# Will this change to a Trainium2 kernel pass its check?

The kernel runs 4 model parts in a row (deberta, fastc, griffin, zamba) on the 8 cores of one Trainium2 chip. It is written with Tile and Bass and kept as a source tree under src/, which a build step joins into one file. The check builds it, runs it in the instruction-level simulator with the race detector on, and compares the outputs with a reference. The source before the change passes.

## The change

~~~diff
--- a/src/common/kit.py
+++ b/src/common/kit.py
@@ -2,6 +2,7 @@
 from src.common.exchange import Window
 BF, F32 = mybir.dt.bfloat16, mybir.dt.float32
 AF, ALU = mybir.ActivationFunctionType, mybir.AluOpType
+ROOT = AF.Abs_reciprocal_sqrt
 ds = bass.ds
 class Kit:
     def __init__(self, tc, ins, outs):
--- a/src/common/norms.py
+++ b/src/common/norms.py
@@ -1,16 +1,19 @@
 from src.common import warm
 from src.common.arena import Span
-from src.common.kit import AF, ALU, F32
+from src.common.kit import AF, ALU, F32, ROOT
 CHUNK = 256
 WARM_BANK, WARM = 3, 9
 def spans(first, last):
     return [Span("ln_stats", 24 * 3, first, last, copies=2), Span("ln_mv", 8, first, last, copies=2), Span("ln_rstd", 4, first, last, copies=2)]
-def rstd_of(k, var, n, eps, scale=1.0):
+def rstd_of(k, var, n, eps, scale=1.0, on_act=True):
     nc, r = k.nc, k.sb("ln_rstd", [128, 1], F32)
-    nc.vector.tensor_scalar(out=r[:n], in0=var, scalar1=scale, scalar2=eps, op0=ALU.mult, op1=ALU.add)
-    nc.gpsimd.tensor_tensor(out=r[:n], in0=r[:n], in1=k["neghalf"][:n], op=ALU.pow)
+    if on_act:
+        nc.scalar.activation(out=r[:n], in_=var, func=ROOT, bias=k[f"eps{eps}"][:n], scale=scale)
+    else:
+        nc.vector.tensor_scalar(out=r[:n], in0=var, scalar1=scale, scalar2=eps, op0=ALU.mult, op1=ALU.add)
+        nc.gpsimd.tensor_tensor(out=r[:n], in0=r[:n], in1=k["neghalf"][:n], op=ALU.pow)
     return r[:n]
-def layer_stats(k, x, eps, parts=(), add=None, dummies=WARM, jobs=0):
+def layer_stats(k, x, eps, parts=(), add=None, dummies=WARM, jobs=0, on_act=True):
     k.idle(jobs, True)
     warm.keep(k, WARM_BANK, dummies)
     n, width = x.shape
@@ -22,7 +25,7 @@
         for at in range(lo, hi, CHUNK):
             k.nc.vector.bn_stats(out=st[:n, at // CHUNK, :], in_=x[:, at : at + CHUNK])
     k.nc.vector.bn_aggr(out=mv[:n], in_=st[:n].rearrange("p a b -> p (a b)"))
-    return mv[:n, 0:1], rstd_of(k, mv[:n, 1:2], n, eps)
+    return mv[:n, 0:1], rstd_of(k, mv[:n, 1:2], n, eps, on_act=on_act)
 def normalize(k, out, x, mean, rstd):
     k.nc.vector.tensor_scalar(out=out, in0=x, scalar1=mean, scalar2=rstd, op0=ALU.subtract, op1=ALU.mult)
 def affine(k, out, between, x, mean, rstd, gain, bias):
--- a/src/common/rms.py
+++ b/src/common/rms.py
@@ -1,6 +1,5 @@
 from src.common.arena import Span
-from src.common.kit import AF, ALU, BF, F32
-ROOT = AF.Abs_reciprocal_sqrt
+from src.common.kit import AF, ALU, BF, F32, ROOT
 def spans(prefix, n, first, last, factors=1, wide=1, sums=1):
     return [Span(f"{prefix}_sq", 2 * n * wide, first, last, copies=2), Span(f"{prefix}_ss", 4 * n, first, last, copies=sums),
             Span(f"{prefix}_rms", 4 * n // 128, first, last, copies=sums), Span(f"{prefix}_rb", 4 * n, first, last, copies=factors)]
--- a/src/deberta/mlp.py
+++ b/src/deberta/mlp.py
@@ -1,5 +1,5 @@
 from src.common import norms
-from src.common.kit import AF, F32
+from src.common.kit import AF, F32, ROOT
 from src.common.matmul import pieces
 from src.common.mlp import CHUNK, Block, feed_forward
 from src.deberta.config import D, EPS, KD, KF, NEXT, OWN
@@ -10,8 +10,7 @@
     def up(kt, c):
         return k.stream.get(f"d_up{c // 2}")[:, kt, c % 2 * CHUNK : (c % 2 + 1) * CHUNK]
     block = Block("d_up", up, [k.stream.get(f"d_up{i}") for i in range(3)], lambda m: k.stream.get(f"d_down{m // 8}")[:, m % 8, :], KD, KF, AF.Gelu_apprx_tanh, k["d_bups"], (k["d_ba"], k["d_bdown"]))
-    feed_forward(k, block, parts, hT, hid, (2, 3, 6), (4, 5), between)
-    k.table(AF.Silu)
+    feed_forward(k, block, parts, hT, hid, (2, 3, 6), (4, 5), lambda: (k.table(ROOT), between()))
     k.stream.advance("d.end")
     y, n, y0 = k.sb("d_y2", [OWN, D], F32), k.sb("d_n2", [OWN, D], F32), k.sb("y0", [OWN, D])
     meanwhile()
--- a/src/deberta/output.py
+++ b/src/deberta/output.py
@@ -1,6 +1,6 @@
 from src.common import norms
 from src.common.arena import Banks
-from src.common.kit import ALU, F32, ds
+from src.common.kit import AF, ALU, F32, ds
 from src.common.matmul import narrow, pieces
 from src.deberta.config import D, EPS, KD, OWN
 def run(k):
@@ -18,5 +18,6 @@
     hT = k.sb("d_hT", [128, KD, OWN])
     cols = k["d_cols_"]
     norms.turn_affine(k, Banks(k, [4, 5]), n[:], hT, lambda i: cols.at("ga", i), lambda i: cols.at("ba", i))
+    k.table(AF.Gelu_apprx_tanh)
     nc.vector.tensor_tensor(out=k.sb("d_x1", [OWN, D], F32)[:], in0=n[:], in1=k["d_ga"][:], op=ALU.mult)
 
--- a/src/fastc/attention.py
+++ b/src/fastc/attention.py
@@ -26,9 +26,6 @@
         nc.gpsimd.tensor_copy(out=out[(slice(None), *dst)], in_=out[(slice(None), *src)])
     k.window.post("mix", out[:].rearrange("p s t -> p (s t)"), rearrange="R (a b) (S t) -> S (R b) a t", sizes={"b": RUN})
     k.stream.advance("f.out", k["f_mixr"][0:1, 0, 0:16])
-    nc.gpsimd.tensor_copy(out=k.sb("tick", [1, 16])[:], in_=k["f_mixr"][0:1, 0, 0:16])
-    k.window.deliver(k["y0"][:])
-    k.stream.start_aside("g_yu")
     k.table(AF.Sigmoid)
     warm.keep(k, 3, 14)
 
--- a/src/fastc/conv.py
+++ b/src/fastc/conv.py
@@ -6,7 +6,9 @@
 def gated(k):
     nc, cols, w = k.nc, k["f_cols_"], k.stream.get("f_pw1")
     n, hT = k.sb("f_n", [WIN, D]), k.sb("f_hT", [128, KD, WIN])
-    mean, rstd = norms.layer_stats(k, k["f_x2"][:], EPS, dummies=11)
+    mean, rstd = norms.layer_stats(k, k["f_x2"][:], EPS, dummies=11, on_act=False)
+    k.window.deliver(k["y0"][:])
+    k.stream.start_aside("g_yu")
     norms.normalize(k, n[:], k["f_x2"][:], mean, rstd)
     norms.turn_affine(k, Banks(k, [4, 5]), n[:], hT, lambda f: cols.at("g_c", f), lambda f: cols.at("b_c", f), order=k["f_perm"][:])
     sig, uT = k.sb("f_sig", [128, KD, WIN], F32), k.sb("f_uT", [128, KD, WIN])
@@ -27,12 +29,11 @@
 def run(k):
     nc, cols = k.nc, k["f_cols_"]
     uT = gated(k)
-    k.stream.start_aside("g_ri")
     ps = k.ps(0, [128, D], F32)
     for f in range(KD):
         accumulate(nc, ps[:OWN, f * 128 : (f + 1) * 128], [(uT[:, f, j : j + OWN], k["f_diag"][:, j, f, :]) for j in range(TAPS)])
     n, sT = k.sb("f_n", [OWN, D]), k.sb("f_sT", [128, KD, OWN])
-    mean, rstd = norms.layer_stats(k, ps[:OWN], EPS)
+    mean, rstd = norms.layer_stats(k, ps[:OWN], EPS, on_act=False)
     banks = Banks(k, [4, 5])
     for lo in range(0, KD, 2):
         def silu(_, turned, lo=lo):
--- a/src/fastc/ffn.py
+++ b/src/fastc/ffn.py
@@ -4,14 +4,14 @@
 from src.common.matmul import pieces
 from src.common.mlp import CHUNK, Block, feed_forward
 from src.fastc.config import D, EPS, KD, KF, OWN
-def block(k, i, x, row, out, between, meanwhile=None, jobs=0, dummies=0):
+def block(k, i, x, row, out, between, meanwhile, jobs=0, dummies=0, on_act=True):
     nc, cols = k.nc, k["f_cols_"]
     n, hT, hid = k.sb("f_n", [OWN, D]), k.sb("f_hT", [128, KD, OWN]), k.sb(f"f_hid{i}", [128, KF, OWN])
-    mean, rstd = norms.layer_stats(k, x, EPS, dummies=dummies, jobs=jobs)
+    mean, rstd = norms.layer_stats(k, x, EPS, dummies=dummies, jobs=jobs, on_act=on_act)
     norms.normalize(k, n[:], x, mean, rstd)
     norms.turn_affine(k, Banks(k, [4, 5]), n[:], hT, lambda f: cols.at(f"g_f{i}", f), lambda f: cols.at(f"b_f{i}", f))
-    if meanwhile:
-        meanwhile()
+    k.table(AF.Silu)
+    meanwhile()
     parts = pieces(k, (0,), OWN, D)
     def up(kt, c):
         return k.stream.get(f"f_up{i}{c // 2}")[:, kt, c % 2 * CHUNK : (c % 2 + 1) * CHUNK]
@@ -21,5 +21,5 @@
 def first(k, between, meanwhile):
     block(k, 1, k["y0"][:, :D], k["f_bf1"], k.sb("f_x1", [128, D], F32)[:OWN], between, meanwhile, dummies=4)
 def second(k, between):
-    block(k, 2, k["f_x3"][:], k["f_bf2"], k.sb("f_x4", [OWN, D], F32)[:], between, jobs=4)
+    block(k, 2, k["f_x3"][:], k["f_bf2"], k.sb("f_x4", [OWN, D], F32)[:], between, lambda: k.stream.start_aside("g_ri"), jobs=4, on_act=False)
 
--- a/src/fastc/qkv.py
+++ b/src/fastc/qkv.py
@@ -1,6 +1,6 @@
 from src.common import norms, warm
 from src.common.arena import Banks
-from src.common.kit import ALU, F32, ds
+from src.common.kit import AF, ALU, F32, ds
 from src.common.matmul import accumulate
 from src.common.softmax import Job
 from src.common.stream import Bundle
@@ -51,6 +51,7 @@
     return Job(0, groups, out=[("act", lambda: k.nc.scalar.copy(out=va[:], in_=ps[:, : 6 * HD].rearrange("p (t e) -> p t e", t=6)))])
 def run(k, meanwhile):
     gather(k)
+    k.table(AF.Exp)
     edges(k)
     prepare(k)
     meanwhile()
--- a/src/griffin/inproj.py
+++ b/src/griffin/inproj.py
@@ -15,7 +15,6 @@
     norms.turn(k, Banks(k, [6]), y1[:], KB, evac)
     k.window.post("h", y1T[:].rearrange("p k t j -> p k (t j)"), repeat="R p k f -> S p k (R f)")
     nc.scalar.activation(out=sq[:], in_=y1[:], func=AF.Square, accum_out=ss[:OWN, 0:1])
-    k.idle(3, True)
     rstd = norms.rstd_of(k, ss[:OWN, 0:1], OWN, EPS, 1.0 / BLOCK)
     ps, row = k.ps(7, [128, OWN], F32), k.sb("g_row", [1, OWN], F32)
     nc.tensor.matmul(ps[:1], lhsT=rstd, rhs=k["ident32"][:OWN, :OWN], start=True, stop=True)
--- a/src/schedule.py
+++ b/src/schedule.py
@@ -1,8 +1,8 @@
 from contextlib import ExitStack
-from src.common import consts, export, mlp, rms, warm
+from src.common import consts, export, mlp, warm
 from src.common.arena import Arena, Banks
 from src.common.counts import CountSets
-from src.common.kit import AF, Kit
+from src.common.kit import AF, ROOT, Kit
 from src.common.stream import Stream
 from src.deberta import attention as d_attention
 from src.deberta import inputs as d_inputs
@@ -44,6 +44,7 @@
 def build_griffin(k):
     k["g_cols_"].build(k, 4)
     g_inputs.build(k)
+    k.table(ROOT)
 def build_zamba(k):
     k["z_cols_"].build(k, 6)
     z_inputs.build(k)
@@ -52,7 +53,7 @@
     d_qkv.first(k)
     d_attention.run(k)
     k.rank("scalar")
-    k.table(AF.Gelu_apprx_tanh)
+    k.table(ROOT)
     f_inputs.patterns(k)
     f_inputs.spread_tables(k)
     d_output.run(k)
@@ -76,18 +77,17 @@
     z_inputs.fold_weights(k)
     k.t["y1_root"] = y1 = export.rows(k, 1, 96, 512)
     g_inproj.expect(k, y1)
-    f_ffn.second(k, lambda: g_inputs.fold_weights(k))
+    f_ffn.second(k, lambda: (g_inputs.fold_weights(k), k.table(ROOT)))
     f_tail.run(k)
 def griffin(k):
     g_inproj.gather(k)
     g_inproj.prepare(k)
     z_inputs.build_rest(k)
-    k.idle(9, True)
-    warm.keep(k, 4, 3)
+    k.idle(12, True)
     g_inproj.residual(k)
+    parts = [g_inproj.project(k, half) for half in range(2)]
     k.window.deliver(k["y1"][:])
     export.store(k, 1, k["y1_root"])
-    parts = [g_inproj.project(k, half) for half in range(2)]
     k.idle(4)
     g_channels.expect(k, **z_inproj.destinations(k))
     k.table(AF.Exp)
@@ -96,7 +96,7 @@
     for send in sends[0]:
         send()
     sends.append(g_recurrent.scan(k, 1, sums[1], *parts[1]))
-    k.table(rms.ROOT)
+    k.table(ROOT)
     warm.keep(k, 3, 8)
     g_output.send_squares(k, 0, g_output.project(k, 0, 10))
     for send in sends[1]:
@@ -107,7 +107,7 @@
     squares = []
     hiddens[0].gated(lambda: squares.append(g_output.project(k, 1, 0)))
     g_output.send_squares(k, 1, squares[0])
-    k.table(rms.ROOT)
+    k.table(ROOT)
     hiddens[0].down()
     hiddens[1].norm()
 def zamba(k):
@@ -115,7 +115,7 @@
     last = k["g_hiddens"][1]
     last.product(0, 0)
     last.gated(lambda: None)
-    k.table(rms.ROOT)
+    k.table(ROOT)
     z_inproj.prepare(k)
     g_mlp.finish(k, 0)
     z_inproj.gather(k)
@@ -145,7 +145,7 @@
     z_output.project(k, 0, mixes[0][1])
     for t in range(2):
         z_output.send_squares(k, t, squares[t])
-    k.table(rms.ROOT)
+    k.table(ROOT)
     z_output.project(k, 1, mixes[1][1])
     k.window.deliver(g_mlp.rows(k, 1)[:], 1)
     export.store(k, 2, y2[1], 256)
--- a/src/zamba/inputs.py
+++ b/src/zamba/inputs.py
@@ -30,6 +30,9 @@
 def build(k):
     cols = k["z_cols_"]
     gains(k, "z_gains", 2 * KB, lambda i: cols.at("g_a", i))
+    neg = k.sb("z_negA", [HEADS, 1], F32)
+    k.nc.scalar.activation(out=neg[:], in_=cols.at("a_log"), func=AF.Exp)
+    k.nc.vector.tensor_scalar(out=neg[:], in0=neg[:], scalar1=-1.0, scalar2=None, op0=ALU.mult)
 def build_rest(k):
     nc, cols = k.nc, k["z_cols_"]
     nc.vector.tensor_copy(out=k.sb("z_skip", [128, HEADS], F32)[:], in_=k["z_skip16"][:])
@@ -37,9 +40,6 @@
     diag = k.sb("z_diag", [128, TILES, TAPS, 128])
     for i in range(TILES):
         diagonals(k, diag[:, i], 128, lambda j: cols.at(f"taps{i}", j), 0.5)
-    neg = k.sb("z_negA", [HEADS, 1], F32)
-    nc.scalar.activation(out=neg[:], in_=cols.at("a_log"), func=AF.Exp)
-    nc.vector.tensor_scalar(out=neg[:], in0=neg[:], scalar1=-1.0, scalar2=None, op0=ALU.mult)
 def fold_weights(k):
     wf = k.sb("z_wf", [128, KB, COLS])
     def part(at, n):
--- a/src/zamba/plan.py
+++ b/src/zamba/plan.py
@@ -10,7 +10,7 @@
     out = [
         s("z_h", KB * ROW, "g.proj", "z.ssd"), s("z_ss8", 2 * ROW, "g.proj", "z.proj"), s("z_x", 2 * ROW, "z.proj", "z.out"), s("z_wf", KB * COLS * 2, "f.ffn2", "z.ssd"), s("z_gains", 2 * KB * 256, "f.qkv", "g.out"),
         s("z_diag", TAPS * TILES * 256, "g.in", "z.conv"), s("z_mask", 256, "d.end", "z.ssd"), s("z_sel", HEADS * 256, "d.end", "z.ssd"), s("z_run3", ROW, "d.end", "z.ssd"), s("z_dskip", HEADS * 256, "g.in", "z.ssd"), s("z_one", 4 * TOKENS, "d.end", "z.ssd"),
-        s("z_negA", 4, "g.in", "z.ssd"), s("z_skip", 4 * HEADS, "g.in"), s("z_dtw", 2 * KB * HEADS * 2, "d.mlp", "z.in"), s("z_skip16", 2 * HEADS, "d.out", "g.in"),
+        s("z_negA", 4, "f.qkv", "z.ssd"), s("z_skip", 4 * HEADS, "g.in"), s("z_dtw", 2 * KB * HEADS * 2, "d.mlp", "z.in"), s("z_skip16", 2 * HEADS, "d.out", "g.in"),
         s("z_gz", 2 * HEADS * ROW, "z.conv", "z.ssd"), s("z_gzo", 2 * HEADS * ROW, "z.conv", "z.ssd"), s("z_t", 2 * ROW, "z.conv", copies=3), s("z_th", 2 * ROW, "z.conv", copies=3), s("z_ct", 2 * ROW, "z.proj", "z.conv", copies=3), s("z_rest", 2 * ROW, "z.proj", "z.conv"), s("z_mid", ROW, "z.proj", "z.conv"), s("z_u", TILES * (TOKENS + PAD + 1) * 2, "z.in", "z.conv"),
         s("z_uc", TILES * ROW, "z.proj", "z.ssd"), s("z_dt", 2 * ROW, "z.proj", "z.ssd", copies=4), s("z_run", 64, "z.proj", "z.ssd"),
         s("z_G", 384 * 2, "z.conv", "z.ssd"), s("z_fade", HEADS * 384 * 2, "z.conv", "z.ssd"), s("z_link", HEADS * 384 * 2, "z.conv", "z.ssd"),
~~~

## Review

The diff moves window.deliver of y0 from src/fastc/attention.py to src/fastc/conv.py, drops the copy into tile tick, and moves deliver of y1 behind g_inproj.project. Which lines in src define and use deliver, expect, post, start_aside and tick?

~~~text
$ grep -rnE 'deliver\(|expect\(|\.post\(|start_aside|"tick"|def collect|\.take\(|export\.|def table|def idle' src
src/griffin/output.py:14:    k.window.post(f"hall{half}", x1g[:], repeat="R p t -> S p R t")
src/griffin/output.py:17:    k.window.post(f"ss{half}", rms.add_squares(k, "g", 7, sq)[:], repeat="R p t -> S (R p) t")
src/griffin/inproj.py:8:def expect(k, root):
src/griffin/inproj.py:16:    k.window.post("h", y1T[:].rearrange("p k t j -> p k (t j)"), repeat="R p k f -> S p k (R f)")
src/griffin/inproj.py:23:    k.window.post("rs", row[:], repeat="R p t -> S p (R t)")
src/griffin/inproj.py:43:        ps = banks.take([128, HALF], F32)
src/griffin/inproj.py:55:        ps = conv.take([128, HALF], F32)
src/griffin/mlp.py:13:        ps = self.ps[m, up] = self.banks.take([128, HALF], F32)
src/griffin/mlp.py:42:        k.window.post(f"got{self.half}", part[:], rearrange="R p S t -> S p R t")
src/griffin/channels.py:9:def expect(k, **more):
src/griffin/channels.py:16:    k.window.post(f"{key}_main{half}", tile[:], repeat="R p t -> S p R t")
src/griffin/channels.py:18:    k.window.post(f"{key}_extra{half}", tile[:EXT], repeat="R (g p) t -> S (R p) g t", sizes={"p": PART})
src/deberta/inputs.py:40:        ps = banks.take([128, KD, 128], BF)
src/deberta/attention.py:32:        k.window.post(f"mix{i}", out[:].rearrange("p u q -> p (u q)"), rearrange="R p (S t) -> S p R t")
src/deberta/qkv.py:27:        ps = banks.take([128, Q], F32)
src/deberta/qkv.py:30:    ps = banks.take([128, Q], F32)
src/schedule.py:65:    y0 = export.rows(k, 0, 96, 768)
src/schedule.py:66:    f_qkv.expect(k, y0)
src/schedule.py:73:    export.store(k, 0, y0)
src/schedule.py:77:    k.t["y1_root"] = y1 = export.rows(k, 1, 96, 512)
src/schedule.py:78:    g_inproj.expect(k, y1)
src/schedule.py:88:    k.window.deliver(k["y1"][:])
src/schedule.py:89:    export.store(k, 1, k["y1_root"])
src/schedule.py:92:    g_channels.expect(k, **z_inproj.destinations(k))
src/schedule.py:114:    y2, y3 = [export.columns(k, 2, 2, 128, half) for half in range(2)], [export.tile(k, "y3_all", 256) for _ in range(2)]
src/schedule.py:129:            z_output.expect(k, *y2, *y3)
src/schedule.py:131:            k.window.deliver(g_mlp.rows(k, 0)[:])
src/schedule.py:132:            export.store(k, 2, y2[0])
src/schedule.py:150:    k.window.deliver(g_mlp.rows(k, 1)[:], 1)
src/schedule.py:151:    export.store(k, 2, y2[1], 256)
src/schedule.py:154:        k.window.deliver(z_output.finish(k, t)[:], 2 + t)
src/schedule.py:155:        export.store(k, 3, y3[t], 128 * t)
src/common/kit.py:23:    def table(self, func):
src/common/kit.py:27:    def idle(self, count, act_only=False):
src/common/stream.py:34:            tick = self.kit.sb("tick", [1, 16], after.dtype)
src/common/stream.py:39:    def start_aside(self, name):
src/common/mlp.py:22:    counts, done = k.counts.take(), {}
src/common/consts.py:6:    return [Span("ident", 256, first, last), Span("ident32", 512, first, last), Span("ones", 256, first, last), Span("neghalf", 4, first, last), Span("spare", 4, first, last), Span("ones8", 512, first, last), Span("ones32", 512, first, last), Span("tick", 64, first, last, copies=2), Span("pick", 
src/common/matmul.py:10:        ps = banks.take([128, n], F32)
src/common/exchange.py:28:    def deliver(self, src, i=0):
(62 lines in all)
~~~

The grep showed export.store(k, 0, y0) at src/schedule.py:73 and store of y1 at line 89, the latter right behind the deliver at line 88. Where does line 73 stand against the attention and conv calls, between which deliver of y0 moves?

~~~text
$ cat -n src/schedule.py | sed -n '18,97p'
18	from src.fastc import output as f_output
19	from src.fastc import plan as f_plan
20	from src.fastc import qkv as f_qkv
21	from src.fastc import tail as f_tail
22	from src.fastc.config import STAGES as F_STAGES
23	from src.griffin import channels as g_channels
24	from src.griffin import inproj as g_inproj
25	from src.griffin import inputs as g_inputs
26	from src.griffin import mlp as g_mlp
27	from src.griffin import output as g_output
28	from src.griffin import plan as g_plan
29	from src.griffin import recurrent as g_recurrent
30	from src.griffin.config import STAGES as G_STAGES
31	from src.zamba import inproj as z_inproj
32	from src.zamba import inputs as z_inputs
33	from src.zamba import output as z_output
34	from src.zamba import plan as z_plan
35	from src.zamba import ssd as z_ssd
36	from src.zamba.config import STAGES as Z_STAGES
37	STAGES = D_STAGES + F_STAGES + G_STAGES + Z_STAGES
38	def load_inputs(k):
39	    d_inputs.load(k)
40	    f_inputs.load(k)
41	def load_later_inputs(k):
42	    g_inputs.load(k)
43	    z_inputs.load(k)
44	def build_griffin(k):
45	    k["g_cols_"].build(k, 4)
46	    g_inputs.build(k)
47	def build_zamba(k):
48	    k["z_cols_"].build(k, 6)
49	    z_inputs.build(k)
50	def deberta(k):
51	    d_inputs.turn_x(k)
52	    d_qkv.first(k)
53	    d_attention.run(k)
54	    k.rank("scalar")
55	    k.table(AF.Gelu_apprx_tanh)
56	    f_inputs.patterns(k)
57	    f_inputs.spread_tables(k)
58	    d_output.run(k)
59	    def behind_up():
60	        z_inputs.load_steps(k)
61	        f_inputs.build(k)
62	        load_later_inputs(k)
63	    return d_mlp.run(k, behind_up, lambda: f_inputs.turn(k))
64	def fastc(k, rest):
65	    y0 = export.rows(k, 0, 96, 768)
66	    f_qkv.expect(k, y0)
67	    def behind_norm():
68	        rest()
69	        z_inputs.patterns(k)
70	    f_ffn.first(k, lambda: build_griffin(k), behind_norm)
71	    f_qkv.run(k, lambda: build_zamba(k))
72	    f_attention.run(k)
73	    export.store(k, 0, y0)
74	    f_output.run(k)
75	    f_conv.run(k)
76	    z_inputs.fold_weights(k)
77	    k.t["y1_root"] = y1 = export.rows(k, 1, 96, 512)
78	    g_inproj.expect(k, y1)
79	    f_ffn.second(k, lambda: g_inputs.fold_weights(k))
80	    f_tail.run(k)
81	def griffin(k):
82	    g_inproj.gather(k)
83	    g_inproj.prepare(k)
84	    z_inputs.build_rest(k)
85	    k.idle(9, True)
86	    warm.keep(k, 4, 3)
87	    g_inproj.residual(k)
88	    k.window.deliver(k["y1"][:])
89	    export.store(k, 1, k["y1_root"])
90	    parts = [g_inproj.project(k, half) for half in range(2)]
91	    k.idle(4)
92	    g_channels.expect(k, **z_inproj.destinations(k))
93	    k.table(AF.Exp)
94	    sums = [g_recurrent.gates(k, half, banks) for half, banks in enumerate(((0, 1, 2), (3, 6, 7)))]
95	    sends = [g_recurrent.scan(k, half, sums[half], *parts[half]) for half in range(1)]
96	    for send in sends[0]:
97	        send()
~~~

The grep placed deliver at src/common/exchange.py:28, and the diff moves two calls of it. What does deliver send, on which queue, and which semaphores or state tie it to expect and to the store that follows?

~~~text
$ cat -n src/common/exchange.py | sed -n '1,60p'
1	from concourse import mybir
2	from concourse.libnrt import PhysicalAddress, get_dma_mask_from_physical, logical_to_physical_core_id
3	CORES = 8
4	GROUPS = [list(range(CORES))]
5	ROOT_ENGINES = 4
6	def route_to_root(arm):
7	    rank = arm.logical % CORES
8	    root = logical_to_physical_core_id(arm.logical - rank, arm.node_id_4, trn_type="TRN2")
9	    free = get_dma_mask_from_physical(arm.pa.phys, root)
10	    usable = [e for e in range(16) if free >> e & 1]
11	    first = rank * ROOT_ENGINES
12	    mask = sum(1 << usable[(first + i) % len(usable)] for i in range(ROOT_ENGINES))
13	    return rank, PhysicalAddress.from_phys(root), mask
14	class Part:
15	    def __init__(self, buf, place, src=None):
16	        self.buf, self.place, self.src = buf, place, src
17	class Window:
18	    def __init__(self, kit, dsts, roots=()):
19	        self.kit, self.dsts, self.roots = kit, dsts, roots
20	        outs = [*dsts.values()] + [root.buf for root in roots]
21	        self.block = kit.tc.collective(replica_groups=GROUPS, shared_outs=outs, sems=len(outs))
22	        self.cc = self.block.__enter__()
23	        self.sems = dict(zip([*dsts, *range(len(roots))], self.cc.sems))
24	    def post(self, name, src, **pattern):
25	        cc, dst, sem = self.cc, self.dsts[name], self.sems[name]
26	        inc = cc.remote_dma_broadcast_einops(dst, src, remote_sem=sem, **pattern)
27	        cc.wait_inc(sem, inc, acquire=[dst])
28	    def deliver(self, src, i=0):
29	        cc, root, sem = self.cc, self.roots[i], self.sems[i]
30	        for arm in self.kit.tc.SwitchCoreId([mybir.EngineType.Pool]):
31	            rank, pa, mask = route_to_root(arm)
32	            cc.remote_dma(root.place(rank), src, remote_sem=sem, pid=pa.pnc, routing_id=pa.rid, dma_engine_mask=mask)
33	            if rank == 0:
34	                cc.wait_inc(sem, CORES * ROOT_ENGINES, acquire=[root.buf])
35	    def close(self):
36	        self.block.__exit__(None, None, None)
~~~

deliver (exchange.py:28-34) issues the remote_dma and, for rank 0, wait_inc acquiring root.buf; schedule.py:73 stores y0 after f_attention.run and before f_conv.run, where deliver now lies. What does export.store do with that buffer, and does it run before any acquire?

~~~text
$ cat -n src/common/export.py | sed -n '1,40p'
1	from src.common.exchange import CORES, Part
2	from src.common.kit import BF
3	def rows(k, index, n, f):
4	    buf = k.nc.dram_tensor(f"root_out{index}", [CORES * n, f], BF)[:, :]
5	    return Part(buf, lambda r: buf[r * n : (r + 1) * n, :])
6	def columns(k, index, a, f, part=0):
7	    buf = k.nc.dram_tensor(f"root_out{index}_{part}", [a * 128, CORES * f], BF)[:, :]
8	    parts = buf.rearrange("(a p) f -> p a f", p=128)
9	    return Part(buf, lambda r: parts[:, :, r * f : (r + 1) * f])
10	def tile(k, name, f):
11	    buf = k.sb(name, [128, CORES * f], BF)[:]
12	    return Part(buf, lambda r: buf[:, r * f : (r + 1) * f])
13	def store(k, index, part, first=0):
14	    n = part.buf.shape[0]
15	    k.nc.sync.dma_start(out=k.outs[index][first : first + n, :], in_=part.buf, cond=k.rank("sync") < 1)
~~~

Those lines set the order at schedule.py:73 and 75: the store of y0 is emitted before the moved deliver in conv. Which lib code decides how a wait_inc with acquire marks a buffer written, and what a read emitted before it meets?

~~~text
$ grep -rnE 'acquire|def wait_inc|shared_outs|def collective' lib/concourse
(library or docs, not printed)
~~~

export.py:15 is a sync dma_start whose in_ is the DRAM tensor root_out0 and cond is rank below 1, so the changed order reads it ahead of the acquire. The grep pointed to quad_alltoall.py:747-757 for wait_inc; what does it record for acquire, and what does remote_dma record nearby?

~~~text
$ cat -n lib/concourse/kernels/custom_comms/quad_alltoall.py | sed -n '700,778p'
(library or docs, not printed)
~~~

The store of y0 has no acquire of root_out0 ahead of it in program order. Which lines of the simulator decide whether a read of a DRAM tensor with unwritten bytes is reported, and whether a remote write against such a read is reported as a race?

~~~text
$ grep -rnE 'uninit|race_detect|RaceDetect|data race|Data race' lib/concourse/bass_interp.py
(library or docs, not printed)
~~~

The lines read at quad_alltoall.py:747-760 are the wait of a subclass and pass acquire as synchronizes; they do not show the base form or what remote_dma records, left open. The moved deliver uses k.window: where is it replaced or closed?

~~~text
$ grep -rnE 'Window\(|window|close\(|y0|add_stage|root_out' src
src/griffin/output.py:14:    k.window.post(f"hall{half}", x1g[:], repeat="R p t -> S p R t")
src/griffin/output.py:17:    k.window.post(f"ss{half}", rms.add_squares(k, "g", 7, sq)[:], repeat="R p t -> S (R p) t")
src/griffin/inproj.py:16:    k.window.post("h", y1T[:].rearrange("p k t j -> p k (t j)"), repeat="R p k f -> S p k (R f)")
src/griffin/inproj.py:23:    k.window.post("rs", row[:], repeat="R p t -> S p (R t)")
src/griffin/mlp.py:42:        k.window.post(f"got{self.half}", part[:], rearrange="R p S t -> S p R t")
src/griffin/channels.py:16:    k.window.post(f"{key}_main{half}", tile[:], repeat="R p t -> S p R t")
src/griffin/channels.py:18:    k.window.post(f"{key}_extra{half}", tile[:EXT], repeat="R (g p) t -> S (R p) g t", sizes={"p": PART})
src/deberta/mlp.py:16:    y, n, y0 = k.sb("d_y2", [OWN, D], F32), k.sb("d_n2", [OWN, D], F32), k.sb("y0", [OWN, D])
src/deberta/mlp.py:20:        norms.affine(k, y0[:, lo:hi], n[:, lo:hi], y[:, lo:hi], mean, rstd, k["d_gm"][:, lo:hi], k["d_bm"][:, lo:hi])
src/deberta/plan.py:19:        Span("d_y2", D * 4, "d.end", "f.ffn1"), Span("d_n2", D * 4, "d.end", "f.ffn1"), Span("y0", D * 2, "d.end", "f.out"),
src/deberta/attention.py:32:        k.window.post(f"mix{i}", out[:].rearrange("p u q -> p (u q)"), rearrange="R p (S t) -> S p R t")
src/schedule.py:65:    y0 = export.rows(k, 0, 96, 768)
src/schedule.py:66:    f_qkv.expect(k, y0)
src/schedule.py:73:    export.store(k, 0, y0)
src/schedule.py:88:    k.window.deliver(k["y1"][:])
src/schedule.py:131:            k.window.deliver(g_mlp.rows(k, 0)[:])
src/schedule.py:150:    k.window.deliver(g_mlp.rows(k, 1)[:], 1)
src/schedule.py:154:        k.window.deliver(z_output.finish(k, t)[:], 2 + t)
src/schedule.py:156:    k.window.close()
src/common/kit.py:12:        self.arena = self.stream = self.window = self.counts = None
src/common/kit.py:31:        if self.window:
src/common/kit.py:32:            self.window.close()
src/common/kit.py:33:        self.window = Window(self, dsts, roots)
src/common/export.py:4:    buf = k.nc.dram_tensor(f"root_out{index}", [CORES * n, f], BF)[:, :]
src/common/export.py:7:    buf = k.nc.dram_tensor(f"root_out{index}_{part}", [a * 128, CORES * f], BF)[:, :]
src/common/exchange.py:35:    def close(self):
src/fastc/inputs.py:18:def window_order(k):
src/fastc/inputs.py:37:    window_order(k)
src/fastc/attention.py:27:    k.window.post("mix", out[:].rearrange("p s t -> p (s t)"), rearrange="R (a b) (S t) -> S (R b) a t", sizes={"b": RUN})
src/fastc/attention.py:30:    k.window.deliver(k["y0"][:])
src/fastc/ffn.py:22:    block(k, 1, k["y0"][:, :D], k["f_bf1"], k.sb("f_x1", [128, D], F32)[:OWN], between, meanwhile, dummies=4)
src/fastc/qkv.py:19:    k.window.post("hall", hT, repeat="R p k f -> S p k (R f)")
src/fastc/qkv.py:22:        k.window.post(name, k["f_x1"][row : row + EDGE], repeat="R p f -> S (R p) f")
src/zamba/output.py:21:    k.window.post(f"got{t}", part[:], rearrange="R p S f -> S p R f")
src/zamba/output.py:23:    k.window.post(f"ss{t}", rms.add_squares(k, "zo", 6 + t, sq)[:], repeat="R p t -> S (R p) t")
src/zamba/inproj.py:11:    k.window.post("z_h", own, repeat="R p t -> S p R t")
src/zamba/inproj.py:12:    k.window.post("z_ss", rms.add_squares(k, "z", 7, rms.squares(k, "z", own, True))[:], repeat="R p t -> S (R p) t")
~~~

The grep of bass_interp.py listed detector hooks but not the rule for unwritten DRAM or for remote writes against earlier reads. Which lines of race_detector.py state the remote DMA write rule and how DRAM accesses are tracked?

~~~text
$ grep -rnE 'DRAM|remote_dma|remote DMA|dram' lib/concourse/race_detector.py
(library or docs, not printed)
~~~

The grep closed nothing on DRAM tracking: race_detector.py:28 only names remote_dma fields. src/deberta/plan.py:19 places y0 until f.out, so the later deliver may read it after that stage. Where does the stream advance past f.out, and which Spans start at f.conv?

~~~text
$ grep -rnE 'advance\("f\.|"f\.(conv|out)"|^STAGES|def advance|self\.arena|deliver|export\.store|class Arena' src
src/griffin/config.py:10:STAGES = ["g.in", "g.proj", "g.gate", "g.scan", "g.out", "g.mlp", "g.down", "g.end"]
src/griffin/plan.py:53:        Load("g_yu", [128, KD, 2 * CH], lambda: channels("w_y", "w_u"), "f.out", "f.ffn2", aside=True),
src/griffin/plan.py:54:        whole("g_gate", [128, KD, HID], tiles("w_mgate"), "f.out", "g.end"), whole("g_up", [128, KD, HID], tiles("w_mup"), "f.out", "g.end"),
src/griffin/plan.py:55:        whole("g_down", [128, MH, D], tiles("w_mdown"), "f.out", "z.in"), whole("g_wo", [128, KR, 128], tiles("w_o"), "f.out", "g.mlp"),
src/griffin/plan.py:56:        Load("g_ri", [128, KR, 2 * CH], lambda: channels("w_r", "w_i"), "f.conv", "g.gate", aside=True),
src/deberta/config.py:10:STAGES = ["d.in", "d.qkv", "d.attn", "d.out", "d.mlp", "d.end"]
src/deberta/plan.py:19:        Span("d_y2", D * 4, "d.end", "f.ffn1"), Span("d_n2", D * 4, "d.end", "f.ffn1"), Span("y0", D * 2, "d.end", "f.out"),
src/schedule.py:37:STAGES = D_STAGES + F_STAGES + G_STAGES + Z_STAGES
src/schedule.py:73:    export.store(k, 0, y0)
src/schedule.py:88:    k.window.deliver(k["y1"][:])
src/schedule.py:89:    export.store(k, 1, k["y1_root"])
src/schedule.py:131:            k.window.deliver(g_mlp.rows(k, 0)[:])
src/schedule.py:132:            export.store(k, 2, y2[0])
src/schedule.py:150:    k.window.deliver(g_mlp.rows(k, 1)[:], 1)
src/schedule.py:151:    export.store(k, 2, y2[1], 256)
src/schedule.py:154:        k.window.deliver(z_output.finish(k, t)[:], 2 + t)
src/schedule.py:155:        export.store(k, 3, y3[t], 128 * t)
src/common/kit.py:12:        self.arena = self.stream = self.window = self.counts = None
src/common/kit.py:18:        tile = self.arena.sb(name, shape, dtype)
src/common/kit.py:22:        return self.arena.ps(bank, shape, dtype)
src/common/arena.py:45:class Arena:
src/common/stream.py:32:    def advance(self, stage, after=None, count=99, queue=None):
src/common/exchange.py:28:    def deliver(self, src, i=0):
src/fastc/config.py:7:STAGES = ["f.ffn1", "f.qkv", "f.attn", "f.out", "f.conv", "f.ffn2", "f.end"]
src/fastc/plan.py:13:        s("f_x1", D * 4, "f.ffn1", "f.out"),
src/fastc/plan.py:16:        s("f_sign", 8, "d.out", "d.end"), s("f_mask", 40, "d.out", "f.conv"), s("f_side", 8, "d.out", "f.conv"),
src/fastc/plan.py:17:        s("f_perm", WIN * 2, "d.out", "f.conv"), s("f_diag", TAPS * KD * 256, "d.mlp", "f.conv"),
src/fastc/plan.py:19:        s("f_va", 6 * HD * 2, "f.qkv", "f.attn"), s("f_mix", 8 * WIN * 2, "f.attn", "f.out"), s("f_mixr", HD // RUN * WIN * 2, "f.ffn1", "f.out"),
src/fastc/plan.py:20:        s("f_x2", D * 4, "f.out", "f.ffn2"), s("f_sig", KD * WIN * 4, "f.conv"), s("f_uT", KD * WIN * 2, "f.conv"),
src/fastc/plan.py:21:        s("f_sT", KD * OWN * 2, "f.conv"), s("f_cv", D * 4, "f.conv"), s("f_x3", D * 4, "f.conv", "f.end"),
src/fastc/plan.py:55:        Load("f_qkv", [128, KD, c], pieces, "d.mlp", "f.attn"), Load("f_wo", [128, HD // RUN, D], wo, "d.mlp", "f.out", whole=True),
src/fastc/plan.py:56:        whole("f_pw1", [128, KD, 1024], tiles("w_pw1"), "d.mlp", "f.conv"), whole("f_pw2", [128, KD, D], tiles("w_pw2"), "d.mlp", "f.conv"),
src/fastc/attention.py:28:    k.stream.advance("f.out", k["f_mixr"][0:1, 0, 0:16])
src/fastc/attention.py:30:    k.window.deliver(k["y0"][:])
src/fastc/qkv.py:57:    k.stream.advance("f.qkv", k["f_hall"][0:1, 0, 0:16])
src/zamba/config.py:10:STAGES = ["z.in", "z.proj", "z.conv", "z.ssd", "z.out", "z.end"]
src/zamba/plan.py:37:        Load("z_z", [128, 2 * KB, CH], [((every,) * 3, z)], "f.out", "g.out"),
~~~

The grep showed y0 ending at f.out and f_sig, f_uT beginning at f.conv; no later literal f. advance was printed, and the arena's treatment of ends is unread. In src/fastc/plan.py, do f_n and f_hT, which gated allocates ahead of the moved deliver, begin after y0 ends?

~~~text
$ cat -n src/fastc/plan.py | sed -n '6,28p'
6	GAINS = {"gout": "g_out", "bout": "b_out"}
7	ROWS = {"bf1": "b_f1down", "bo": "b_o", "bpw2": "b_pw2", "bf2": "b_f2down"}
8	def spans():
9	    s = Span
10	    out = [
11	        s("f_n", D * 2, "f.ffn1", "f.end", copies=2), s("f_hT", KD * WIN * 2, "f.ffn1", "f.end", copies=2),
12	        s("f_bup1", FF // 4 * 2, "d.in", "f.ffn1"), s("f_bup2", FF // 4 * 2, "d.in", "f.ffn2"), s("f_hid1", KF * OWN * 2, "f.ffn1"), s("f_hid2", KF * OWN * 2, "f.ffn2"),
13	        s("f_x1", D * 4, "f.ffn1", "f.out"),
14	        s("f_hall", KD * TOKENS * 2, "f.ffn1", "f.attn"),
15	        s("f_cs", 6 * 32 * 2, "d.in", "d.out", copies=2), s("f_cs4", 6 * 128 * 2, "d.out", "d.end", copies=2), s("f_C", TOKENS * 2, "d.end", "f.qkv"), s("f_S", TOKENS * 2, "d.end", "f.qkv"),
16	        s("f_sign", 8, "d.out", "d.end"), s("f_mask", 40, "d.out", "f.conv"), s("f_side", 8, "d.out", "f.conv"),
17	        s("f_perm", WIN * 2, "d.out", "f.conv"), s("f_diag", TAPS * KD * 256, "d.mlp", "f.conv"),
18	        s("f_rot", 384 * 4, "f.qkv", copies=4), s("f_qT", TOKENS, "f.qkv", "f.attn", copies=2), s("f_kT", TOKENS * 2, "f.qkv", "f.attn"),
19	        s("f_va", 6 * HD * 2, "f.qkv", "f.attn"), s("f_mix", 8 * WIN * 2, "f.attn", "f.out"), s("f_mixr", HD // RUN * WIN * 2, "f.ffn1", "f.out"),
20	        s("f_x2", D * 4, "f.out", "f.ffn2"), s("f_sig", KD * WIN * 4, "f.conv"), s("f_uT", KD * WIN * 2, "f.conv"),
21	        s("f_sT", KD * OWN * 2, "f.conv"), s("f_cv", D * 4, "f.conv"), s("f_x3", D * 4, "f.conv", "f.end"),
22	        s("f_x4", D * 4, "f.end"), s("f_n5", D * 4, "f.end"), s("y1", D * 2, "f.end", "g.end"),
23	    ]
24	    out += vectors.spans("f", {n: D for n in GAINS} | {"rows1": len(ROWS) * D}, "d.in", "f.end")
25	    out += Columns.spans("f_cols", 87, "d.in", "d.end", "f.end")
26	    return out + softmax.spans("f.attn", "f.attn", 384) + norms.spans("f.ffn1", "f.end")
27	def columns(ins):
28	    def v(name):
~~~

f_n and f_hT begin at f.ffn1 and end at f.end, so they coexist with y0; arena.py stays unread. The store at schedule.py:73 before deliver remains the heavy risk. In integration.py, which the earlier grep pointed to at line 7088, what orders a read of a shared_outs buffer emitted before its wait_inc acquire?

~~~text
$ grep -rnE 'acquire|shared_out|peers may|may write|unordered|race' lib/concourse/kernels/custom_comms/integration.py
(library or docs, not printed)
~~~

The integration.py lines printed show no rule for a shared_outs read ahead of its acquire, so the library's report on it stays unread. What weighs is the order at schedule.py:73-75 against the deliver moved into conv; does the run report it as unordered accesses to root_out0?

## Verdict

1. The change moves window.deliver of y0 from src/fastc/attention.py:30 into gated in src/fastc/conv.py, called by f_conv.run at src/schedule.py:75. The store of y0 stays at schedule.py:73, after f_attention.run.
2. exchange.py:32 makes each core write its rows of root_out0 on the root; line 34 traces, for rank 0, a wait_inc with acquire=[root.buf]. export.py:15 then reads that whole buffer by a sync dma_start, cond rank below 1. Before the change the deliver, and so the acquire, preceded the store.
3. Now the store is emitted first. No semaphore in the lines read makes a peer's write wait for the root's read, and no acquire precedes that read. The risk likely fires: remote writes and the store touch root_out0 unordered. The data would also be stale, but the race detector likely reports first. The library rule for unwritten DRAM was not read, so NaN or wrong values stay possible.
4. For y1 the diff moves deliver and store together, deliver first, so this fault does not repeat.
5. Lifetime: y0 ends at f.out (deberta/plan.py:19). f_n, f_hT and norms spans begin at f.ffn1 and f_x2 at f.out (fastc/plan.py:11, 20, 26), so they coexist with y0; f_sig and f_uT come after the deliver in the diff. arena.py was not read, so this is open but light.
6. The activation tables, PSUM banks, z_negA and stream moves were not followed and stay open.

Forecast: data race.

## The check

~~~text
tile_stack_deberta_fastc_griffin_zamba.py: 50 modules, 2043 lines
E   concourse.bass_interp.WorkerRaceCondition: Worker process crashed during simulation: 1 (exit code 1)
E   Worker 1 raised bass_rust.RaceCondition: Multi-core race on root_out0: prior op issued by core 0, current op issued by core 0 (detected on core 0)
E   READ(root_out0) without proper synchronization with prior op WRITE(root_out0) that updates collective_6_88 to 4, but this READ only waited on collective_6_88 >= 0. The current op is SDMA packets on HWDGE queue of SP (qSPDynamicHW) engines 0,1,2,3,4,5,6,7,8,9,10,11,12,13,14,15 (#193 on engine 0).
E   Prior Instruction I-2007 :  PL RemoteDMAHostgenTriggerAnt wait:S[monotonic_255]>=R[Pool_monotonic_255_cnt] out=[dt.bfloat16@root_out0_set:[[1, 1], [1, 73728]]] in=[dt.bfloat16@y0_0_1304_set:[[768, 96], [1, 768]]] local_sem_update=SyncUpdate(sync_type='semaphore', id=161, ant_name='DMAHOSTGEN0_88', update_mode='sem-add-imm', update_value=4, update_reg=None) dma_engine_masks=[15] alu_ops=[0] n_srcs=[1] n_dsts=[1] dst_core_ids=[4] dst_routing_ids=[0] dst_write_sems=[142] dst_write_sem_names=['collective_6_88'] src_core_ids=[256] src_read_sems=[256] src_read_sem_names=['']  layer=timed_kernel
E   Current Instruction I-1971 :  SP DMACopy out=[dt.bfloat16@out_0_set:R[SP_tmp_12076][[18432, 32], [1, 18432]], R64[SP_bcreg1_lo:SP_bcreg1_hi]] in=[dt.bfloat16@root_out0_set:[[18432, 32], [1, 18432]], R64[SP_bcreg1_lo:SP_bcreg1_hi]] queue=qSPDynamicHW mode=Copy oob_is_err=False cce_op=AluOpType.bypass single_packet=False ant_dge_precooked=False  update:S[DMAHW1_88]+=16 layer=timed_kernel
E   Prior WRITE AP: PhysicalAccessPattern(ap=[[1, 1], [1, 73728]], offset=0, dtype=dt.bfloat16, dynamic_ap_info=None, memref='root_out0', memsetref='root_out0_set', shape_register=None, bass_ap=None)
E   Current READ AP: PhysicalAccessPattern(ap=[[18432, 32], [1, 18432]], offset=0, dtype=dt.bfloat16, dynamic_ap_info=None, memref='root_out0', memsetref='root_out0_set', shape_register=None, bass_ap=None)
E   Shadow view of prior WRITE:1343
E   Shadow view of current READ:1521
E   Prior Instruction Traceback:
E     File "test_sim_stack_deberta_fastc_griffin_zamba.py", line 1161, in test_tile_stack_deberta_fastc_griffin_zamba
E       _rtest()
E     File "test_sim_stack_deberta_fastc_griffin_zamba.py", line 867, in test_tile_stack_deberta_fastc_griffin_zamba
E       _ret = tile_stack_deberta_fastc_griffin_zamba_kernel(tc, ins, outs)
E     File "src/main.py:9, in tile_stack_deberta_fastc_griffin_zamba_kernel
E       schedule__run(tc, ins, outs)
E     File "src/schedule.py:167, in schedule__run
E       schedule__fastc(k, schedule__deberta(k))
E     File "src/schedule.py:76, in schedule__fastc
E       fastc_conv__run(k)
E     File "src/fastc/conv.py:31, in fastc_conv__run
E       uT = fastc_conv__gated(k)
E     File "src/fastc/conv.py:10, in fastc_conv__gated
E       k.window.deliver(k["y0"][:])
E     File "src/common/exchange.py:32, in deliver
E       cc.remote_dma(root.place(rank), src, remote_sem=sem, pid=pa.pnc, routing_id=pa.rid, dma_engine_mask=mask)
E     File "concourse/tile.py", line 1128, in remote_dma
E   Current Instruction Traceback:
E     File "test_sim_stack_deberta_fastc_griffin_zamba.py", line 1161, in test_tile_stack_deberta_fastc_griffin_zamba
E       _rtest()
E     File "test_sim_stack_deberta_fastc_griffin_zamba.py", line 867, in test_tile_stack_deberta_fastc_griffin_zamba
E       _ret = tile_stack_deberta_fastc_griffin_zamba_kernel(tc, ins, outs)
E     File "src/main.py:9, in tile_stack_deberta_fastc_griffin_zamba_kernel
E       schedule__run(tc, ins, outs)
E     File "src/schedule.py:167, in schedule__run
E       schedule__fastc(k, schedule__deberta(k))
E     File "src/schedule.py:74, in schedule__fastc
E       common_export__store(k, 0, y0)
E     File "src/common/export.py:15, in common_export__store
E       k.nc.sync.dma_start(out=k.outs[index][first : first + n, :], in_=part.buf, cond=k.rank("sync") < 1)
E   caused by RuntimeError: in instruction I-1971: OpDebugInfo(OpDebugInfoData { op_name: None, tensorizer_id: None, filename: Some("tile_stack_deberta_fastc_griffin_zamba.py"), lineno: Some(339), bass_funcname: Some("common_export__store"), kernel_name: Some("test_tile_stack_deberta_fastc_griffin_zamba:timed_kernel"), 
1 failed
~~~

## Finding the cause

The race detector named READ I-1971, the store at schedule.py:74, against WRITE I-2007, the deliver in gated, so the order risk fired. Does the changed schedule still have the window of y0 open between f_conv.run and g_inproj.expect, where the store could go?

~~~text
$ cat -n src/schedule.py | sed -n '60,100p'
60	    def behind_up():
61	        z_inputs.load_steps(k)
62	        f_inputs.build(k)
63	        load_later_inputs(k)
64	    return d_mlp.run(k, behind_up, lambda: f_inputs.turn(k))
65	def fastc(k, rest):
66	    y0 = export.rows(k, 0, 96, 768)
67	    f_qkv.expect(k, y0)
68	    def behind_norm():
69	        rest()
70	        z_inputs.patterns(k)
71	    f_ffn.first(k, lambda: build_griffin(k), behind_norm)
72	    f_qkv.run(k, lambda: build_zamba(k))
73	    f_attention.run(k)
74	    export.store(k, 0, y0)
75	    f_output.run(k)
76	    f_conv.run(k)
77	    z_inputs.fold_weights(k)
78	    k.t["y1_root"] = y1 = export.rows(k, 1, 96, 512)
79	    g_inproj.expect(k, y1)
80	    f_ffn.second(k, lambda: (g_inputs.fold_weights(k), k.table(ROOT)))
81	    f_tail.run(k)
82	def griffin(k):
83	    g_inproj.gather(k)
84	    g_inproj.prepare(k)
85	    z_inputs.build_rest(k)
86	    k.idle(12, True)
87	    g_inproj.residual(k)
88	    parts = [g_inproj.project(k, half) for half in range(2)]
89	    k.window.deliver(k["y1"][:])
90	    export.store(k, 1, k["y1_root"])
91	    k.idle(4)
92	    g_channels.expect(k, **z_inproj.destinations(k))
93	    k.table(AF.Exp)
94	    sums = [g_recurrent.gates(k, half, banks) for half, banks in enumerate(((0, 1, 2), (3, 6, 7)))]
95	    sends = [g_recurrent.scan(k, half, sums[half], *parts[half]) for half in range(1)]
96	    for send in sends[0]:
97	        send()
98	    sends.append(g_recurrent.scan(k, 1, sums[1], *parts[1]))
99	    k.table(ROOT)
100	    warm.keep(k, 3, 8)
~~~

The message shows the store is a DMACopy on the SP queue. A later store will wait for arrivals on that queue, so what stands there matters: on which queues do start_aside and advance in src/common/stream.py, the first on lines that the diff moves and the second on lines it leaves in place, issue their loads?

~~~text
$ cat -n src/common/stream.py | sed -n '1,60p'
1	from src.common.arena import Span
2	from src.common.kit import BF
3	SEMAPHORES = 16
4	PIECE_BYTES = 2048
5	DMA_DONE = 16
6	class Load:
7	    def __init__(self, name, shape, pieces, when, until, urgent=False, whole=False, aside=False):
8	        self.aside = aside
9	        self.name, self.shape, self.when, self.until, self.urgent, self.nbytes = name, shape, when, until, urgent, 2
10	        for d in shape[1:]:
11	            self.nbytes *= d
12	        self.given = pieces if callable(pieces) else lambda: pieces
13	        self.whole = whole
14	    @property
15	    def pieces(self):
16	        return self.given() if self.whole else [p for piece in self.given() for p in split(*piece)]
17	    def span(self):
18	        return Span("w_" + self.name, self.nbytes, self.when, self.until)
19	def split(where, src):
20	    tiles = src.shape[1]
21	    step = max(1, PIECE_BYTES // (2 * src.shape[2]))
22	    first = where[1].start or 0
23	    for lo in range(0, tiles, step):
24	        hi = min(tiles, lo + step)
25	        yield (where[0], slice(first + lo, first + hi), *where[2:]), src[:, lo:hi, :]
26	class Stream:
27	    def __init__(self, kit, loads, stages):
28	        self.kit, self.tiles, self.turn = kit, {}, 0
29	        self.loads = sorted((load for load in loads if not load.aside), key=lambda load: (stages.index(load.when), not load.urgent))
30	        self.aside = {load.name: load for load in loads if load.aside}
31	        self.sems = [kit.tc.alloc_semaphore(f"ring{i}") for i in range(SEMAPHORES)]
32	    def advance(self, stage, after=None, count=99, queue=None):
33	        if after is not None:
34	            tick = self.kit.sb("tick", [1, 16], after.dtype)
35	            self.kit.nc.sync.dma_start(out=tick[:, : after.shape[-1]], in_=after)
36	        while self.loads and self.loads[0].when == stage and count:
37	            self.start(self.loads.pop(0), queue or self.kit.nc.sync)
38	            count -= 1
39	    def start_aside(self, name):
40	        self.start(self.aside[name], self.kit.nc.gpsimd, self.kit.tc.alloc_semaphore("aside_" + name))
41	    def start(self, load, queue, sem=None):
42	        k = self.kit
43	        if sem is None:
44	            sem = self.sems[self.turn % SEMAPHORES]
45	            self.turn += 1
46	        tile, pieces = k.sb("w_" + load.name, load.shape, BF), load.pieces
47	        self.tiles[load.name] = tile
48	        with k.tc.tile_critical(name="load_" + load.name, done={(sem, DMA_DONE * len(pieces)): [tile]}):
49	            for where, src in pieces:
50	                queue.dma_start(out=tile[where], in_=src).then_inc(sem, DMA_DONE)
51	    def get(self, name):
52	        return self.tiles[name]
53	class Bundle:
54	    def __init__(self, kit, name, queue=None):
55	        self.kit, self.name, self.queue, self.moves = kit, name, queue or kit.nc.sync, []
56	    def dma_start(self, *, out, in_):
57	        self.moves.append((out, in_))
58	    def start(self, *sources):
59	        tc = self.kit.tc
60	        sem = tc.alloc_semaphore(self.name)
~~~

The deliver frame in the message reads y0_0_1304 from conv.py:10, while y0's span ends at f.out and arena.py was left unread. How does the arena treat a span's end, so that a later read of y0 would find its own bytes?

~~~text
$ cat -n src/common/arena.py | sed -n '1,79p'
1	import random
2	from concourse import bass
3	SBUF_BYTES = 192 * 1024
4	BANK_BYTES = 2048
5	BANKS = 8
6	ALIGN = 32
7	TRIES = 400
8	class Span:
9	    def __init__(self, name, nbytes, first, last=None, copies=1):
10	        self.name, self.first, self.last, self.copies = name, first, last or first, copies
11	        self.nbytes = -(-nbytes // ALIGN) * ALIGN
12	def lay_out(spans, stages):
13	    at = {s: i for i, s in enumerate(stages)}
14	    named = {}
15	    for s in spans:
16	        one = named.setdefault(s.name, (s.nbytes, s.copies, []))
17	        assert one[:2] == (s.nbytes, s.copies) and at[s.first] <= at[s.last], s.name
18	        one[2].append((at[s.first], at[s.last]))
19	    def size(item):
20	        return item[1][0] * item[1][1]
21	    def life(item):
22	        return sum(b - a + 1 for a, b in item[1][2])
23	    seed = random.Random(1)
24	    for _ in range(TRIES):
25	        by_size, by_life, noise = seed.uniform(0.5, 2.5), seed.uniform(0, 3), seed.uniform(0, 1)
26	        order = sorted(named.items(), key=lambda x: -(size(x) ** by_size) * life(x) ** by_life * seed.uniform(1 - noise / 2, 1 + noise))
27	        plan, peak = place(order)
28	        if peak <= SBUF_BYTES:
29	            return plan
30	    use = [sum(size(item) for item in named.items() if any(a <= i <= b for a, b in item[1][2])) // 1024 for i in range(len(stages))]
31	    raise AssertionError(f"no plan fits: KB used by stage are {dict(zip(stages, use))}")
32	def place(items):
33	    placed, plan = [], {}
34	    for name, (nbytes, copies, lives) in items:
35	        size = nbytes * copies
36	        busy = sorted((o, o + n) for o, n, other in placed if any(x <= b and a <= y for a, b in lives for x, y in other))
37	        off = 0
38	        for lo, hi in busy:
39	            if off + size <= lo:
40	                break
41	            off = max(off, hi)
42	        placed.append((off, size, lives))
43	        plan[name] = (off, nbytes, copies)
44	    return plan, max(o + n for o, n, _ in placed)
45	class Arena:
46	    def __init__(self, tc, stack, spans, stages):
47	        self.plan = lay_out(spans, stages)
48	        self.turn = {}
49	        self.sbuf = stack.enter_context(tc.tile_pool(name="arena", bufs=1))
50	        self.psum = stack.enter_context(tc.tile_pool(name="banks", bufs=1, space=bass.MemoryType.PSUM))
51	    def sb(self, name, shape, dtype):
52	        off, nbytes, copies = self.plan[name]
53	        i = self.turn.get(name, 0)
54	        self.turn[name] = i + 1
55	        return self.sbuf.tile(shape, dtype, name=f"{name}_{i}", tag=f"{name}_{i}", offset=off + nbytes * (i % copies))
56	    def ps(self, bank, shape, dtype):
57	        i = self.turn["bank"] = self.turn.get("bank", 0) + 1
58	        return self.psum.tile(shape, dtype, name=f"ps{i}", tag=f"ps{i}", offset=bank * BANK_BYTES)
59	class Banks:
60	    def __init__(self, kit, banks, width=1):
61	        self.kit, self.banks, self.width, self.i = kit, banks, width, 0
62	    def take(self, shape, dtype):
63	        bank = self.banks[self.i % len(self.banks)]
64	        self.i += 1
65	        return self.kit.ps(bank, shape, dtype)
~~~

The message places the deliver at conv.py:10 in gated. Which tiles does conv allocate ahead of and behind that deliver, and does any tile starting at f.conv come ahead of it?

~~~text
$ cat -n src/fastc/conv.py | sed -n '1,55p'
1	from src.common import norms
2	from src.common.arena import Banks
3	from src.common.kit import AF, ALU, F32
4	from src.common.matmul import accumulate, narrow, pieces, wide
5	from src.fastc.config import D, EDGE, EPS, KD, OWN, TAPS, WIN
6	def gated(k):
7	    nc, cols, w = k.nc, k["f_cols_"], k.stream.get("f_pw1")
8	    n, hT = k.sb("f_n", [WIN, D]), k.sb("f_hT", [128, KD, WIN])
9	    mean, rstd = norms.layer_stats(k, k["f_x2"][:], EPS, dummies=11, on_act=False)
10	    k.window.deliver(k["y0"][:])
11	    k.stream.start_aside("g_yu")
12	    norms.normalize(k, n[:], k["f_x2"][:], mean, rstd)
13	    norms.turn_affine(k, Banks(k, [4, 5]), n[:], hT, lambda f: cols.at("g_c", f), lambda f: cols.at("b_c", f), order=k["f_perm"][:])
14	    sig, uT = k.sb("f_sig", [128, KD, WIN], F32), k.sb("f_uT", [128, KD, WIN])
15	    def evac(m, ps):
16	        f = m % KD
17	        if m < KD:
18	            nc.scalar.activation(out=sig[:, f, :], in_=ps, func=AF.Sigmoid, bias=cols.at("b_pw1", KD + f), scale=1.0)
19	            for i, part in enumerate((slice(0, EDGE), slice(WIN - EDGE, WIN))):
20	                if m == KD - 1:
21	                    nc.vector.tensor_scalar(out=sig[:, :, part], in0=sig[:, :, part], scalar1=k["f_side"][:, i : i + 1], scalar2=None, op0=ALU.mult)
22	        else:
23	            nc.vector.scalar_tensor_tensor(out=uT[:, f, :], in0=ps, scalar=cols.at("b_pw1", f), in1=sig[:, f, :], op0=ALU.add, op1=ALU.mult)
24	    def weight(kt, m):
25	        at = ((m + KD) % (2 * KD)) * 128
26	        return w[:, kt, at : at + 128]
27	    wide(k, Banks(k, [2, 3, 6, 7]), 2 * KD, WIN, weight, lambda kt: hT[:, kt, :], KD, evac)
28	    return uT
29	def run(k):
30	    nc, cols = k.nc, k["f_cols_"]
31	    uT = gated(k)
32	    ps = k.ps(0, [128, D], F32)
33	    for f in range(KD):
34	        accumulate(nc, ps[:OWN, f * 128 : (f + 1) * 128], [(uT[:, f, j : j + OWN], k["f_diag"][:, j, f, :]) for j in range(TAPS)])
35	    n, sT = k.sb("f_n", [OWN, D]), k.sb("f_sT", [128, KD, OWN])
36	    mean, rstd = norms.layer_stats(k, ps[:OWN], EPS, on_act=False)
37	    banks = Banks(k, [4, 5])
38	    for lo in range(0, KD, 2):
39	        def silu(_, turned, lo=lo):
40	            for i in range(2):
41	                f = lo + i
42	                nc.scalar.activation(out=sT[:, f, :], in_=turned[:, i, :], func=AF.Silu, bias=cols.at("b_dw", f), scale=cols.at("g_dw", f))
43	        part = slice(lo * 128, (lo + 2) * 128)
44	        norms.normalize(k, n[:, part], ps[:OWN, part], mean, rstd)
45	        norms.turn(k, banks, n[:, part], 2, silu)
46	    w = k.stream.get("f_pw2")
47	    parts = pieces(k, (1,), OWN, D)
48	    narrow(k, parts, lambda f: sT[:, f, :], lambda f: w[:, f, :], KD, (k["f_bpw2"],))
49	    nc.vector.tensor_tensor(out=k.sb("f_x3", [OWN, D], F32)[:], in0=parts[0][1], in1=k["f_x2"][:OWN], op=ALU.add)
~~~

gated allocates f_n and f_hT before the deliver and f_sig, f_uT after it; the arena keeps spans sharing a stage apart, so y0 is apart from f_n and f_hT. start_aside uses gpsimd, and conv.py shows no sync load. Does the store pass once it follows f_conv.run?

The detector names root_out0 on core 0: READ I-1971, the SP DMACopy from export.py:15 called at schedule.py:74, against WRITE I-2007, the remote_dma of exchange.py:32 called from conv.py:10. The read waited on collective_6_88 >= 0, while the write brings it to 4. Before the change attention.py:30 delivered y0, so wait_inc with acquire=[root.buf] at exchange.py:34 preceded the store, which therefore waited for the 8 * 4 increments. The change moved the deliver into gated, called through f_conv.run at schedule.py:76, and left the store at line 74. So the store now stands ahead of that wait_inc, and its read did not wait for these increments. The next try places the store behind f_conv.run, still ahead of g_inproj.expect at line 79.

~~~diff
--- a/src/schedule.py
+++ b/src/schedule.py
@@ -71,9 +71,9 @@
     f_ffn.first(k, lambda: build_griffin(k), behind_norm)
     f_qkv.run(k, lambda: build_zamba(k))
     f_attention.run(k)
-    export.store(k, 0, y0)
     f_output.run(k)
     f_conv.run(k)
+    export.store(k, 0, y0)
     z_inputs.fold_weights(k)
     k.t["y1_root"] = y1 = export.rows(k, 1, 96, 512)
     g_inproj.expect(k, y1)
~~~

The race on root_out0 likely goes, since the store then follows the acquire and waits for 32 increments of its semaphore. The check likely passes; a fault in the moved activation tables, z_negA or the y1 order, not followed in full, could still show.

~~~text
tile_stack_deberta_fastc_griffin_zamba.py: 50 modules, 2043 lines
Relative error of output 0 in the simulator: 3.491e-03
Relative error of output 1 in the simulator: 4.760e-03
Relative error of output 2 in the simulator: 7.048e-03
Relative error of output 3 in the simulator: 8.094e-03
1 passed
~~~

The fix was run again with one part left out at a time (lines of the changed kernel):
- src/schedule.py:74: needed; without it: E   concourse.bass_interp.WorkerRaceCondition: Worker process crashed during simulation: 1 (exit code 1)
- src/schedule.py:77: needed; without it: E   AssertionError: relative error 1.000000e+00 > 2e-2 in output 0

## Why

The change moved the deliver of y0 from src/fastc/attention.py into gated in src/fastc/conv.py, but left export.store(k, 0, y0) at src/schedule.py:74, ahead of f_conv.run at line 76. The store, a DMACopy on the SP queue, was thus traced ahead of the wait_inc in deliver that names root_out0 in acquire=. The check failed with a RaceCondition on root_out0: the READ only waited on collective_6_88 >= 0, while the remote write from conv.py:10 updates it to 4. With the store moved behind f_conv.run and nothing else altered, the check passed. With the store at line 74 kept as well, a WorkerRaceCondition came back. In these runs, with the deliver in conv, a store of y0 ahead of its deliver raced, and a single store behind it held.

Read before the verdict: src/schedule.py:18-97, src/common/exchange.py:1-60, src/common/export.py:1-40, lib/concourse/kernels/custom_comms/quad_alltoall.py:700-778, src/fastc/plan.py:6-28.
